# Will this change to a Trainium2 kernel pass its check?

The kernel runs 3 model parts in a row (tinystar, lstm, stablelm) on the 8 cores of one Trainium2 chip. It is written with Tile and Bass and kept as a source tree under src/, which a build step joins into one file. The check builds it, runs it in the instruction-level simulator with the race detector on, and compares the outputs with a reference. The source before the change passes.

## The change

~~~diff
--- a/src/late.py
+++ b/src/late.py
@@ -1,7 +1,7 @@
 from src.stablelm.layer import Attention
 from src.tinystar import handover
 LATE = """
-    d0 r0 d1 k2 w1  r1 p0 d2 k1  s r2 d3 b1 k1 b1  r3 o b4 d4 p2 b1  b4 r4 b4  b1 d5 b1 p3 b1  r5 d6 p4 y2-5
+    d0 r0 x1 d1 k2 w1  r1 x2 p0 d2 k1  s r2 d3 b1 k3 b1  r3 o b4 d4 p2 b1  b4 r4 b4  b1 d5 b1 p3 b1  r5 d6 p4 y2-5
     b4 r6 b5 d7 p5  r7 p6 v y5-7 c v b1 p7 b1
 """
 def late_layers(core, lstm, keys, angles, y0, outs):
@@ -12,6 +12,8 @@
             lstm.drive(int(value))
         elif kind == "r":
             lstm.step(int(value))
+        elif kind == "x":
+            lstm.receive(int(value))
         elif kind == "p":
             lstm.project(int(value))
         elif kind == "s":
--- a/src/lstm/layer.py
+++ b/src/lstm/layer.py
@@ -1,31 +1,35 @@
 from src.common.exchange import ToFirst, store_on_first
 from src.common.types import BF16, P
 from src.lstm.config import SEQS, STEPS
-from src.lstm.output import EARLY, order_inputs, own_inputs, project_rows, rows_on_first, share_rows, store_early_rows
+from src.lstm.output import EARLY, OwnInputs, project_rows, rows_on_first, share_rows, store_early_rows
 from src.lstm.state import turn_state
 from src.lstm.step import Gates, NextState
 class Lstm:
-    def __init__(self, core, loaded, xt):
-        self.core, self.xt = core, xt
+    def __init__(self, core, loaded, lstm_input):
+        self.core, self.input = core, lstm_input
         state, self.cell = turn_state(core, *loaded)
         self.states = {0: state}
         stream = core.stream
         self.w_in, self.w_back, self.w_o = stream.get("w_in"), stream.get("w_back"), stream.get("lstm_o")
-        self.x_mine, self.raws = own_inputs(core, xt)
+        self.own = OwnInputs(core, lstm_input)
+        self.own.load(0)
         self.rows = core.arena.tile("y1_mine", [SEQS, STEPS, P], BF16, name="y1_mine")
         self.gates, self.early, self.sent = {}, None, []
     def drive(self, t):
         self.gates[t] = Gates(self.core, t)
-        self.gates[t].drive(self.xt, self.w_in)
+        self.gates[t].drive(self.input, self.w_in)
     def step(self, t):
         following = NextState(self.core, t)
         self.gates[t].recur(self.states[t], self.w_back)
         self.cell, mine = self.gates[t].close(self.cell)
         self.states[t + 1] = following.share(mine)
     def project(self, t):
-        if t == 0:
-            order_inputs(self.core, self.x_mine, self.raws)
-        project_rows(self.core, t, self.x_mine, self.states[t + 1], self.w_o, self.rows[:, t, :])
+        if t < len(self.input.tiles):
+            self.own.order(t)
+        project_rows(self.core, t, self.own.tile, self.states[t + 1], self.w_o, self.rows[:, t, :])
+    def receive(self, part):
+        self.input.send(part)
+        self.own.load(part)
     def share(self):
         self.early = share_rows(self.core, self.rows[:, 0:EARLY, :], lambda: self.project(EARLY - 1))
     def open(self, first, stop):
--- a/src/lstm/output.py
+++ b/src/lstm/output.py
@@ -3,20 +3,20 @@
 from src.common.types import BF16, F32, P
 from src.lstm.config import KT, SEQS, STEPS
 EARLY = 2
-def own_inputs(core, xt):
-    mine = core.arena.tile("x_mine", [P, STEPS, SEQS], BF16, name="x_mine")
-    at, first, raws = 0, 0, []
-    for part in xt:
-        n = part.shape[-1] // 12
-        raw = core.arena.tile("x_raw", [P, 8, 12 * n], BF16, at=at, name=f"x_raw{first}")
-        core.nc.sync.dma_start(out=raw[:], in_=part[:, :, bass.ds(core.pid % 6, 1), :].squeeze(2))
-        raws.append((raw, first, n))
-        at, first = at + 192 * n, first + n
-    return mine, raws
-def order_inputs(core, mine, raws):
-    for raw, first, n in raws:
-        out = mine[:, first : first + n, :].rearrange("p t (c j) -> p t c j", c=8)
-        core.nc.vector.tensor_copy(out, raw[:].rearrange("p c (t j) -> p t c j", j=12))
+class OwnInputs:
+    def __init__(self, core, lstm_input):
+        self.core, self.input, self.raw = core, lstm_input, {}
+        self.tile = core.arena.tile("x_mine", [P, STEPS, SEQS], BF16, name="x_mine")
+    def load(self, part):
+        tile = self.input.tiles[part]
+        raw = self.core.arena.tile("x_raw", [P, 8, tile.shape[-1]], BF16, at=576 * part, name=f"x_raw{part}")
+        self.core.nc.sync.dma_start(out=raw[:], in_=tile[:, :, bass.ds(self.core.pid % 6, 1), :].squeeze(2))
+        self.raw[part] = raw
+    def order(self, part):
+        raw = self.raw[part]
+        first = sum(t.shape[-1] for t in self.input.tiles[:part]) // 12
+        out = self.tile[:, first : first + raw.shape[-1] // 12, :].rearrange("p t (c j) -> p t c j", c=8)
+        self.core.nc.vector.tensor_copy(out, raw[:].rearrange("p c (t j) -> p t c j", j=12))
 def project_rows(core, t, x_mine, state, w_o, out):
     nc = core.nc
     bank = core.arena.bank("rows", [SEQS, P], F32, name=f"y1_{t}_bank")
--- a/src/lstm/step.py
+++ b/src/lstm/step.py
@@ -2,9 +2,6 @@
 from src.common.types import ACT, ALU, BF16, F32, P
 from src.lstm.config import KT, SEQS
 I, F, G, O = range(4)
-def inputs(xt, t, k):
-    part, t = (xt[0], t) if t < 2 else (xt[1], t - 2)
-    return part[:, :, k % 6, 12 * t : 12 * (t + 1)]
 class Gates:
     def __init__(self, core, t):
         self.core, self.t = core, t
@@ -14,13 +11,13 @@
         return self.banks[gate // 2][:, gate % 2, :]
     def matmul(self, gate, lhsT, rhs, start=False, stop=False):
         self.core.nc.tensor.matmul(self.part(gate), lhsT, rhs, start=start, stop=stop, skip_group_check=True)
-    def drive(self, xt, w_in):
+    def drive(self, lstm_input, w_in):
         core = self.core
         ones = core.consts.ones[0:1, 0:SEQS]
         for gate in range(4):
             self.matmul(gate, core.rows_late.at("gates", P * gate, P), ones, start=gate % 2 == 0)
             for k in range(KT):
-                self.matmul(gate, w_in[:, k, gate, :], inputs(xt, self.t, k))
+                self.matmul(gate, w_in[:, k, gate, :], lstm_input.at(self.t, k))
     def recur(self, state, w_back):
         for gate in range(4):
             for k in range(KT):
--- a/src/schedule.py
+++ b/src/schedule.py
@@ -33,12 +33,12 @@
             core.rows_late = Rows(core, "rows_late", rows, core.nc.gpsimd)
             late.extend([lstm_state.load_state(core, ins), stablelm_weights.load_angles(core, ins)])
         keys = Keys(core, "turn_keys")
-        x, (xt, handover_exchange) = tinystar.run(core, x, load_rest, keys)
+        x, lstm_input = tinystar.run(core, x, load_rest, keys)
         loaded, angles = late
         y0 = handover.round_output(core, x)
-        handover.send_input(core, y0, handover_exchange)
+        lstm_input.send_first(y0)
         keys.role = "late"
         core.nc.scalar.preload_act_table(ACT.Exp)
-        keys.turn_groups(4)
-        late_layers(core, Lstm(core, loaded, xt), keys, angles, y0, outs)
+        keys.turn_groups(2)
+        late_layers(core, Lstm(core, loaded, lstm_input), keys, angles, y0, outs)
 
--- a/src/tinystar/handover.py
+++ b/src/tinystar/handover.py
@@ -1,31 +1,44 @@
 from src.common.exchange import Gather, ToFirst, store_on_first
 from src.common.types import BF16, P
 from src.tinystar.config import KT, TOKENS, WIDTH
-FIRST = 32
-SOON = 24
+FIRST, STEP = 32, 12
+PARTS = ((0, 2), (2, 5), (5, 8))
 def round_output(core, x):
     y0 = core.arena.tile("y0", [P, WIDTH], BF16, name="y0")
     core.nc.vector.tensor_copy(y0[:], x[:])
     return y0
-CUTS = ((FIRST, FIRST + SOON), (FIRST + SOON, TOKENS))
-def open_handover(core):
-    tiles, at = [], 0
-    for i, (lo, hi) in enumerate(CUTS):
-        tiles.append(core.arena.tile("xt", [P, 8, KT, hi - lo], BF16, at=at, name=f"xt{i}"))
-        at += 16 * KT * (hi - lo)
-    return tiles, Gather(core, [t[:].rearrange("p r k m -> p r (k m)") for t in tiles])
-def send_input(core, y0, exchange):
-    arena, eye, parts, at = core.arena, core.consts.eye, [], 0
-    bank = arena.bank("narrow", [P, KT, TOKENS], BF16, turn=0, name="y0t_bank")
-    for k in range(KT):
-        core.nc.tensor.transpose(bank[:, k, :], y0[:, k * P : (k + 1) * P], eye[:])
-    for i, (lo, hi) in enumerate(CUTS):
-        packed = arena.tile("y0t", [P, KT, hi - lo], BF16, at=at, name=f"y0t{i}")
-        core.nc.vector.tensor_copy(packed[:], bank[:, :, lo:hi])
-        parts.append(packed[:].rearrange("p k m -> p (k m)"))
-        at += 2 * KT * (hi - lo)
-    marks = exchange.send(parts, "R p f -> S p R f")
-    core.stream.open("xt", marks[1])
+class Input:
+    def __init__(self, core):
+        self.core, self.tiles, self.packed, at = core, [], [], 0
+        for first, stop in PARTS:
+            n = STEP * (stop - first)
+            self.tiles.append(core.arena.tile("xt", [P, 8, KT, n], BF16, at=at, name=f"xt{first}"))
+            at += 16 * KT * n
+        self.exchange = self.gather(0)
+    def gather(self, part):
+        return Gather(self.core, [self.tiles[part][:].rearrange("p r k m -> p r (k m)")])
+    def send_first(self, y0):
+        arena, eye, at = self.core.arena, self.core.consts.eye, 0
+        bank = arena.bank("narrow", [P, KT, TOKENS], BF16, turn=0, name="y0t_bank")
+        for k in range(KT):
+            self.core.nc.tensor.transpose(bank[:, k, :], y0[:, k * P : (k + 1) * P], eye[:])
+        for first, stop in PARTS:
+            lo, hi = FIRST + STEP * first, FIRST + STEP * stop
+            packed = arena.tile("y0t", [P, KT, hi - lo], BF16, at=at, name=f"y0t{first}")
+            self.core.nc.vector.tensor_copy(packed[:], bank[:, :, lo:hi])
+            self.packed.append(packed)
+            at += 512
+            if first == 0:
+                self.core.stream.open("xt", self.send(0, self.exchange))
+    def send(self, part, exchange=None):
+        exchange = exchange or self.gather(part)
+        (mark,) = exchange.send([self.packed[part][:].rearrange("p k m -> p (k m)")], "R p f -> S p R f")
+        return mark
+    def part_of(self, t):
+        return next((i, t - first) for i, (first, stop) in enumerate(PARTS) if t < stop)
+    def at(self, t, k):
+        part, place = self.part_of(t)
+        return self.tiles[part][:, :, k % KT, STEP * place : STEP * (place + 1)]
 def send_output(core, y0):
     rows = core.nc.dram_tensor("y0_first", [8 * P, WIDTH], BF16)
     slots = rows[:, :].rearrange("(m c) d -> c m d", c=8)
--- a/src/tinystar/layer.py
+++ b/src/tinystar/layer.py
@@ -3,7 +3,7 @@
 from src.common.exchange import Gather
 from src.tinystar.attend import Attention
 from src.tinystar.config import HEAD, HEADS, LAYERS, TOKENS, WIDTH
-from src.tinystar.handover import open_handover
+from src.tinystar.handover import Input
 from src.tinystar.project import keys_and_values, normed, queries
 from src.tinystar.ffn import feed_forward
 from src.tinystar.output import attention_output
@@ -48,7 +48,7 @@
         mix = attention.run()
         attention_output(core, i, x, mix)
         if i == LAYERS - 1:
-            handover = open_handover(core)
+            lstm_input = Input(core)
         if i:
             keys.turn_groups(1, "SS")
         h = normed(core, x, i, "g_m", "b_m", f"m{i}")
@@ -56,5 +56,5 @@
         if i == 0:
             core.stable_gains.turn("total")
         keys.turn_groups(1 + i, "SS")
-    return x, handover
+    return x, lstm_input
 
~~~

## Review

The change splits the xt exchange into three parts and sends two of them later from late_layers. Which files does src/ hold, so that the exchange, arena and stream code can be located?

~~~text
$ wc -l src/*
    1 src/NAME
  206 src/build.py
   24 src/common/arena.py
   47 src/common/consts.py
   24 src/common/core.py
   50 src/common/exchange.py
    7 src/common/matmul.py
   14 src/common/norm.py
    7 src/common/order.py
   21 src/common/pipe.py
   36 src/common/plan.py
    2 src/common/ring.py
   58 src/common/stream.py
   21 src/common/transpose.py
    9 src/common/types.py
   33 src/common/vectors.py
   37 src/late.py
   21 src/loads.py
    4 src/lstm/config.py
   43 src/lstm/layer.py
   43 src/lstm/output.py
   10 src/lstm/plan.py
   27 src/lstm/state.py
   54 src/lstm/step.py
   18 src/lstm/weights.py
   19 src/main.py
   43 src/schedule.py
   42 src/stablelm/cache.py
   12 src/stablelm/config.py
   51 src/stablelm/layer.py
   36 src/stablelm/mix.py
   32 src/stablelm/output.py
   40 src/stablelm/plan.py
   80 src/stablelm/project.py
   22 src/stablelm/scores.py
   48 src/stablelm/softmax.py
   23 src/stablelm/weights.py
  113 src/tinystar/attend.py
   14 src/tinystar/config.py
   55 src/tinystar/ffn.py
   35 src/tinystar/handover.py
   59 src/tinystar/layer.py
   12 src/tinystar/output.py
   24 src/tinystar/plan.py
   46 src/tinystar/project.py
   26 src/tinystar/weights.py
 1649 total
~~~

The listing shows the source files, among them src/common/exchange.py with 50 lines. How does Gather allocate its semaphores, and which waits guard the remote writes?

~~~text
$ cat -n src/common/exchange.py | sed -n '1,50p'
1	from concourse import mybir
2	from concourse.libnrt import ArmIdentity, PhysicalAddress, logical_to_physical_core_id
3	from concourse.replica_groups import get_dma_mask_from_physical
4	from src.common.types import CORES, GROUP
5	class Gather:
6	    def __init__(self, core, outs, stream=None):
7	        self.outs, self.local_inc = outs, core.nc.gpsimd.remote_dma_broadcast_local_sem_inc
8	        self.manager = core.tc.collective(replica_groups=GROUP, shared_outs=outs, sems=2 * len(outs), stream=stream)
9	        self.collective = self.manager.__enter__()
10	    def send(self, parts, pattern, sizes=None):
11	        cc, sent = self.collective, []
12	        for recv, local, out, mine in zip(cc.sems[::2], cc.sems[1::2], self.outs, parts):
13	            form = dict(repeat=pattern, sizes=sizes, local_sem=local)
14	            sent.append((recv, cc.remote_dma_broadcast_einops(out, mine, remote_sem=recv, **form), out))
15	            cc.wait_inc(local, self.local_inc, acquire_for_writing=[mine])
16	        marks = [cc.wait_inc(recv, inc, acquire=[out]) for recv, inc, out in sent]
17	        self.manager.__exit__(None, None, None)
18	        return marks
19	def route_to_first(arm):
20	    rank = arm.logical % CORES
21	    phys = logical_to_physical_core_id(arm.logical - rank, arm.node_id_4)
22	    first = PhysicalAddress.from_phys(phys, arm.node_id_4)
23	    return rank, first.pnc, first.rid, get_dma_mask_from_physical(arm.pa.phys, first.phys)
24	def arriving_on_first():
25	    sums = {}
26	    for k in range(128):
27	        rank, _, _, mask = route_to_first(arm := ArmIdentity(k, n=128))
28	        sums.setdefault(arm.logical - rank, []).append(bin(mask).count("1"))
29	    (total,) = {sum(counts) for counts in sums.values()}
30	    return total
31	class ToFirst:
32	    def __init__(self, core, slots):
33	        self.core, self.slots, ties_none = core, slots, dict(stream="first", alternate_barrier_sems=True)
34	        outs = [out for out, _ in slots]
35	        self.manager = core.tc.collective(replica_groups=GROUP, shared_outs=outs, sems=2 * len(outs), **ties_none)
36	        self.collective = self.manager.__enter__()
37	    def send(self, parts):
38	        cc = self.collective
39	        for arm in self.core.tc.SwitchCoreId([mybir.EngineType.Pool], n=128):
40	            rank, pid, routing_id, mask = route_to_first(arm)
41	            route = dict(pid=pid, routing_id=routing_id, dma_engine_mask=mask)
42	            for (_, slot), mine, recv, sent in zip(self.slots, parts, cc.sems[::2], cc.sems[1::2]):
43	                cc.remote_dma(slot(rank), mine, remote_sem=recv, local_sem=sent, **route)
44	                cc.wait_inc(sent, bin(mask).count("1"), acquire_for_writing=[mine])
45	            if rank == 0:
46	                for (out, _), recv in zip(self.slots, cc.sems[::2]):
47	                    cc.wait_inc(recv, arriving_on_first(), acquire=[out])
48	        self.manager.__exit__(None, None, None)
49	def store_on_first(core, engine, out, source):
50	    engine.dma_start(out=out, in_=source, cond=core.pid < 1)
~~~

Gather takes two semaphores per output, and sends with acquire_for_writing on its source. The listing also names src/stablelm/plan.py with 40 lines. Which spots and bytes does it declare, and which are shared, x_raw among them?

~~~text
$ cat -n src/stablelm/plan.py | sed -n '1,40p'
1	FIXED = [("stable_gains_rows", 2048)]
2	WORK = [
3	    ("y0", 1536),
4	    ("values", 8192),
5	    ("sx", 2048),
6	    ("query_blocks", 2048),
7	    ("v_new", 512),
8	    ("scores", 2048),
9	    ("top", 256),
10	    ("spread_max", 512),
11	]
12	SHARED = {"x_raw": "query_blocks", "y2_mine": "v_new", "smix": "spread_max"}
13	WEIGHTS = {"sk": 0, "sv": 8192, "so": 55296, "sq": 63488}
14	GAP, GAP_BYTES = 16384, 20480
15	EARLY = [
16	    ("sxn", 2048),
17	    ("sh", 4096),
18	    ("qk", 2048),
19	    ("turning", 1024),
20	    ("product", 1024),
21	    ("sq", 512),
22	    ("angles_cast", 64),
23	]
24	LATE = [
25	    ("shifted", 2048),
26	    ("weight_blocks", 4096),
27	    ("new_diagonal", 1024),
28	    ("srec", 2048),
29	    ("smix_half", 2048),
30	    ("sx_mine", 512),
31	    ("smix_all", 4096),
32	    ("y2", 4096),
33	]
34	BANKS = {"late": (5, 1, 2), "qkv": (5, 2, 1), "odd": (7, 1, 1)}
35	def values_spot(group):
36	    if group < 2:
37	        return "values", 4096 * group
38	    if group < 4:
39	        return "ring", WEIGHTS["sq"] + 4096 * (group - 2)
40	    return ("ring", 4096 * (group - 4)) if group < 8 else ("keys", 4096 * (group - 8))
~~~

The stablelm plan puts x_raw in query_blocks. The change puts the sends of parts 1 and 2 into late_layers in src/late.py. How do the letters in LATE map to calls, and in which order do those calls come?

~~~text
$ cat -n src/late.py | sed -n '1,37p'
1	from src.stablelm.layer import Attention
2	from src.tinystar import handover
3	LATE = """
4	    d0 r0 d1 k2 w1  r1 p0 d2 k1  s r2 d3 b1 k1 b1  r3 o b4 d4 p2 b1  b4 r4 b4  b1 d5 b1 p3 b1  r5 d6 p4 y2-5
5	    b4 r6 b5 d7 p5  r7 p6 v y5-7 c v b1 p7 b1
6	"""
7	def late_layers(core, lstm, keys, angles, y0, outs):
8	    attention = kept = None
9	    for piece in LATE.split():
10	        kind, _, value = piece[0], None, piece[1:]
11	        if kind == "d":
12	            lstm.drive(int(value))
13	        elif kind == "r":
14	            lstm.step(int(value))
15	        elif kind == "p":
16	            lstm.project(int(value))
17	        elif kind == "s":
18	            lstm.share()
19	            attention = Attention(core, keys, angles, lstm.early, lambda: lstm.open(7, 8))
20	        elif kind == "k":
21	            keys.turn_groups(int(value), "SS" if attention else "VS")
22	        elif kind == "b":
23	            attention.emit(int(value))
24	        elif kind == "w":
25	            core.warm(int(value), "odd")
26	        elif kind == "o":
27	            kept = handover.send_output(core, y0)
28	        elif kind == "c":
29	            lstm.store_early(outs[1])
30	            handover.store_output(core, kept, outs[0])
31	        elif kind == "y":
32	            first, stop = value.split("-")
33	            lstm.send(int(first), int(stop))
34	        elif kind == "v":
35	            lstm.store(outs[1])
36	    attention.store(outs[2])
37	    lstm.store(outs[1])
~~~

The stablelm plan shows x_raw and query_blocks on the same bytes, and the listing names src/stablelm/project.py with 80 lines. Where is the query_blocks tile made?

~~~text
$ cat -n src/stablelm/project.py | sed -n '1,80p'
1	from src.common.matmul import accumulate
2	from src.common.norm import normalize
3	from src.common.types import ACT, ALU, BF16, F32, P, X
4	from src.stablelm.config import BLOCKS, EPS, HEAD, HEADS, MINE, ROTARY, SEQS, UNIQUE
5	def take_rows(core, rows):
6	    x = core.arena.tile("sx", [P, UNIQUE], BF16, name="sx")
7	    core.nc.scalar.copy(x[96:P, :].rearrange("s (r u) -> s r u", r=8), rows[0:32, :, 1, :])
8	    core.nc.vector.tensor_copy(x[0:96, :].rearrange("s (r u) -> s r u", r=8), rows[:, :, 0, :])
9	    core.warm_on(x[:, 0:512], 6, "odd")
10	    return x
11	def normed(core, x):
12	    xn = core.arena.tile("sxn", [P, UNIQUE], BF16, name="sxn")
13	    normalize(core, xn[:], x[:], UNIQUE, EPS, "s", chunk=512)
14	    return xn
15	def turned(core, xn):
16	    arena, nc = core.arena, core.nc
17	    h = arena.tile("sh", [P, 2, BLOCKS, SEQS], BF16, name="sh")
18	    view = xn[:].rearrange("t (p k) -> t k p", k=BLOCKS)
19	    banks = [arena.bank("late", [P, BLOCKS // 2, SEQS], BF16, turn=j, name=f"sh_bank{j}") for j in range(2)]
20	    for k in range(BLOCKS):
21	        nc.tensor.transpose(banks[k // 4][:, k % 4, :], view[:, k, :], core.consts.eye[:])
22	    for a in range(2):
23	        for k in range(BLOCKS // 2):
24	            for j in (k, k + 4):
25	                source, out = banks[j // 4][:, j % 4, :], h[:, a, j, :]
26	                gain, bias = core.stable_gains.at("g", a, j), core.stable_gains.at("b", a, j)
27	                if j < 4 or (j == 4 and a == 0):
28	                    nc.vector.tensor_scalar(out, source, gain, bias, ALU.mult, ALU.add)
29	                else:
30	                    nc.scalar.activation(out, source, ACT.Identity, bias=bias, scale=gain)
31	    return h
32	def queries_keys_values(core, h):
33	    bank = core.arena.bank("qkv", [P, 3, MINE], F32, name="sqkv_bank")
34	    ones = core.consts.ones[0:1, 0:SEQS]
35	    for i, name in enumerate(("q", "k", "v")):
36	        w = core.stream.get(f"s{name}")
37	        order = [(a, k) for a in range(2) for k in (0, 4, 1, 5, 2, 6, 3, 7)]
38	        pairs = [(h[:, a, k, :], w[:, BLOCKS * a + k, :]) for a, k in order]
39	        accumulate(core.nc, bank[:, i, :], pairs + [(ones, core.rows_late.at(f"s_b_{name}", 0, MINE))])
40	        yield
41	    return bank
42	def rotated(core, bank, angles):
43	    arena, nc = core.arena, core.nc
44	    qk = arena.tile("qk", [P, 2 * HEADS, HEAD], F32, name="qk")
45	    source = bank[:, 0:2, :].rearrange("b i (h e) -> b (i h) e", e=HEAD)
46	    nc.scalar.copy(qk[:, :, 2 * ROTARY :], source[:, :, 2 * ROTARY :])
47	    shape = [P, 2 * HEADS, ROTARY]
48	    cos, sin = (angles[:, i, :].unsqueeze(1).to_broadcast(shape) for i in range(2))
49	    lo, hi = source[:, :, 0:ROTARY], source[:, :, ROTARY : 2 * ROTARY]
50	    part = lambda i: arena.tile("turning", shape, F32, at=256 * i, name=f"turning{i}")
51	    a, b, c, d = (part(i) for i in range(4))
52	    nc.vector.tensor_tensor(a[:], lo, cos, ALU.mult)
53	    nc.vector.tensor_tensor(b[:], hi, sin, ALU.mult)
54	    nc.vector.tensor_tensor(c[:], hi, cos, ALU.mult)
55	    nc.vector.tensor_tensor(d[:], lo, sin, ALU.mult)
56	    nc.vector.tensor_tensor(qk[:, :, 0:ROTARY], a[:], b[:], ALU.subtract)
57	    nc.vector.tensor_tensor(qk[:, :, ROTARY : 2 * ROTARY], c[:], d[:], ALU.add)
58	    return qk
59	def new_scores(core, qk):
60	    arena, nc = core.arena, core.nc
61	    product = arena.tile("product", [P, HEADS, HEAD], F32, name="product")
62	    nc.vector.tensor_tensor(product[:], qk[:, 0:HEADS, :], qk[:, HEADS:, :], ALU.mult)
63	    out = arena.tile("small", [P, HEADS], F32, at=384, name="new_scores")
64	    nc.vector.tensor_reduce(out[:], product[:], X, ALU.add)
65	    return out
66	def turned_queries(core, qk):
67	    arena, nc = core.arena, core.nc
68	    out = arena.tile("query_blocks", [P, 2, 2, 2, SEQS], BF16, name="query_blocks")
69	    nc.gpsimd.memset(out[:], 0.0)
70	    q = arena.tile("sq", [P, MINE], BF16, name="sq")
71	    nc.vector.tensor_copy(q[:].rearrange("b (h e) -> b h e", e=HEAD), qk[:, 0:HEADS, :])
72	    bank = arena.bank("odd", [P, 2, SEQS], BF16, name="sq_bank")
73	    for i in range(2):
74	        nc.tensor.transpose(bank[:, i, :], q[:, i * P : (i + 1) * P], core.consts.eye[:])
75	    for half in range(2):
76	        for par in range(2):
77	            target = out[half * HEAD : (half + 1) * HEAD, half, :, par, :]
78	            source = bank[par * HEAD : (par + 1) * HEAD, :, :]
79	            (nc.vector.tensor_copy if par else nc.scalar.copy)(target, source)
80	    return out
~~~

The tile query_blocks is made in turned_queries, at src/stablelm/project.py line 68. LATE emits b pieces through attention.emit. Which phases does each emitted piece of src/stablelm/layer.py run, in order?

~~~text
$ cat -n src/stablelm/layer.py | sed -n '1,51p'
1	from src.common.types import BF16, P
2	from src.stablelm import mix as mixing
3	from src.stablelm import project, softmax
4	from src.stablelm.config import MINE
5	from src.stablelm.scores import scores
6	from src.stablelm.output import MixExchange, output, own_rows, store_output
7	from src.stablelm.weights import cast_angles
8	class Attention:
9	    def __init__(self, core, keys, angles, rows, open_last):
10	        self.core, self.rows = core, None
11	        self.pieces = task(self, core, keys, angles, rows, open_last)
12	    def emit(self, n=1):
13	        for _ in range(n):
14	            next(self.pieces)
15	    def store(self, out):
16	        store_output(self.core, self.rows, out)
17	def task(layer, core, keys, angles, rows, open_last):
18	    arena, nc = core.arena, core.nc
19	    angles = cast_angles(core, angles)
20	    x = project.take_rows(core, rows)
21	    xn = project.normed(core, x)
22	    yield
23	    h = project.turned(core, xn)
24	    yield
25	    bank = yield from project.queries_keys_values(core, h)
26	    qk = project.rotated(core, bank, angles)
27	    v_new = arena.tile("v_new", [P, MINE], BF16, name="v_new")
28	    nc.vector.tensor_copy(v_new[:], bank[:, 2, :])
29	    new = project.new_scores(core, qk)
30	    yield
31	    queries = project.turned_queries(core, qk)
32	    own = own_rows(core, x)
33	    yield
34	    s = yield from scores(core, keys, queries)
35	    weights = softmax.cleared_weights(core)
36	    top = softmax.tops(core, s)
37	    yield
38	    negative, wide = softmax.maxima(core, top, new)
39	    yield
40	    spread = softmax.spread_maxima(core, wide)
41	    softmax.cache_weights(core, s, spread, weights)
42	    diagonal = softmax.new_weights(core, new, negative)
43	    yield
44	    exchange = MixExchange(core)
45	    mix = yield from mixing.mixed(core, weights, diagonal, v_new, exchange.open)
46	    every = exchange.send(mix)
47	    yield
48	    layer.rows, send = output(core, own, every, open_last)
49	    yield
50	    send()
51	    yield
~~~

The order is x0 in p0, x1 in share's p1, x2 in p2, and query_blocks first comes in the seventh piece, after p2, so x_raw is read before that tile is made. Where does the library define collective, its barriers and wait_inc?

~~~text
$ grep -rnE 'def collective|alternate_barrier_sems|barrier_sem|def remote_dma_broadcast_einops|def wait_inc|acquire_for_writing' lib/concourse
(library or docs, not printed)
~~~

The order above leaves the own inputs and the shared rows open. When does src/lstm/output.py's share_rows call project(1)?

~~~text
$ cat -n src/lstm/output.py | sed -n '1,43p'
1	from concourse import bass
2	from src.common.exchange import Gather
3	from src.common.types import BF16, F32, P
4	from src.lstm.config import KT, SEQS, STEPS
5	EARLY = 2
6	def own_inputs(core, xt):
7	    mine = core.arena.tile("x_mine", [P, STEPS, SEQS], BF16, name="x_mine")
8	    at, first, raws = 0, 0, []
9	    for part in xt:
10	        n = part.shape[-1] // 12
11	        raw = core.arena.tile("x_raw", [P, 8, 12 * n], BF16, at=at, name=f"x_raw{first}")
12	        core.nc.sync.dma_start(out=raw[:], in_=part[:, :, bass.ds(core.pid % 6, 1), :].squeeze(2))
13	        raws.append((raw, first, n))
14	        at, first = at + 192 * n, first + n
15	    return mine, raws
16	def order_inputs(core, mine, raws):
17	    for raw, first, n in raws:
18	        out = mine[:, first : first + n, :].rearrange("p t (c j) -> p t c j", c=8)
19	        core.nc.vector.tensor_copy(out, raw[:].rearrange("p c (t j) -> p t c j", j=12))
20	def project_rows(core, t, x_mine, state, w_o, out):
21	    nc = core.nc
22	    bank = core.arena.bank("rows", [SEQS, P], F32, name=f"y1_{t}_bank")
23	    nc.tensor.matmul(bank[:], x_mine[:, t, :], core.consts.eye[:], start=True, stop=False)
24	    nc.tensor.matmul(bank[:], core.consts.ones[0:1, 0:SEQS], core.rows_late.at("lstm_b_o", 0, P), start=False, stop=False)
25	    for k in range(KT):
26	        nc.tensor.matmul(bank[:], state[:, k, :], w_o[:, k, :], start=False, stop=k == KT - 1)
27	    nc.vector.tensor_copy(out, bank[:])
28	def share_rows(core, mine, fill):
29	    rows = core.arena.tile("y1", [SEQS, 8, EARLY, P], BF16, name="y1_early")
30	    exchange = Gather(core, [rows[:].rearrange("s r t u -> s r (t u)")], "rows")
31	    fill()
32	    flat = mine.rearrange("s t u -> s (t u)")
33	    (mark,) = exchange.send([flat], "R (c j) f -> S (j c) R f", sizes={"c": 8})
34	    core.stream.open("rows", mark)
35	    return rows
36	def store_early_rows(core, rows, out):
37	    for t in range(EARLY):
38	        step = out[SEQS * t : SEQS * (t + 1), :].rearrange("s (r u) -> s r u", u=P)
39	        core.nc.sync.dma_start(out=step, in_=rows[:, :, t, :])
40	def rows_on_first(core, first, stop):
41	    rows = core.nc.dram_tensor(f"y1_from{first}", [SEQS * (stop - first), 8 * P], BF16)
42	    slots = rows[:, :].rearrange("(t j c) (r u) -> r c j t u", j=12, c=8, u=P)
43	    return rows, (rows[:, :], lambda rank: slots[rank])
~~~

The src lines show project(1) filled between opening and sending the rows Gather. The grep pointed to lib/concourse/tile.py lines 727 to 801 for wait_inc. What order does wait_inc give between the tile accesses, the ready signal and the next use of the slot?

~~~text
$ cat -n lib/concourse/tile.py | sed -n '727,806p'
(library or docs, not printed)
~~~

The same grep showed lib/concourse/bass.py line 1303 onward on sets taken in turn. Where in lib/concourse/tile.py are a collective's stream, key, slot and ready signal handled?

~~~text
$ grep -rnE 'def (_?[a-z_]*(ready|slot|stream|barrier|collective)[a-z_]*)|stream is None|SETS_IN_TURN|in_flight|ring_key' lib/concourse/tile.py
(library or docs, not printed)
~~~

The same grep put _collective_alloc at line 2324 of lib/concourse/tile.py. Which waits does a new collective's ready signal take for shared slots?

~~~text
$ cat -n lib/concourse/tile.py | sed -n '2395,2474p'
(library or docs, not printed)
~~~

In tile.py a ready signal waits for the arrivals announced earlier on the slots it takes, except on slots that the previous collective settled. The wait_inc text named shared SBUF write blocks: xt2 and xt5 place peers 6*36*2=432 bytes apart, no multiple of 32. What size is that block, and what happens when two senders share one?

~~~text
$ grep -rnE '[Ww]rite block|partial write|read-modify-write|SBUF_WRITE|WRITE_BLOCK|32-byte|32 bytes|32 B' docs
(library or docs, not printed)
~~~

The docs grep did not show the size of the write block; it showed a 32-byte SBUF alignment row for DMA transposes and no rule on two senders in one block. That point stays open. Does the changed kernel pass its check?

## Verdict

1. The change splits xt into three Gathers; x1 goes before d1 and x2 before d2, while the first drives that read their tiles are d2 and d5. Each send names its packed source for writing in wait_inc (exchange.py line 15).
2. x_raw shares bytes with query_blocks. order(0), order(1) and order(2) run at p0, in s and at p2; query_blocks comes in piece seven, after p2. The x_raw parts end at 384, 1152 and 1728 of 2048 bytes.
3. Steps 0-1, 2-4 and 5-7 of x_mine are ordered before their projections.
4. The three Gathers share one token, and a ready signal waits for the arrivals announced earlier on the slots it takes, except on slots that the previous collective settled (tile.py lines 2422-2425), so reused counts are likely safe; the number of slots was not read.
5. Open, and the heaviest risk: peers write xt2 and xt5 432 bytes apart, no multiple of 32, where the old strides 288 and 864 were multiples. No line read makes two senders in one block a race. It is weighed as likely harmless, so the kernel likely passes.

Forecast: passes.

## The check

~~~text
tile_stack_tinystar_lstm_stablelm.py: 44 modules, 1504 lines
Relative error of output 0 in the simulator: 4.516e-03
Relative error of output 1 in the simulator: 4.788e-03
Relative error of output 2 in the simulator: 5.884e-03
1 passed
~~~

## What the pass rests on

The changed kernel passed all three outputs. The order under test is x1, which fills xt2, before d2, the first drive that reads steps 2 to 4. Does lib/concourse/tile.py itself refuse a read of a tile that nothing has written yet in trace order?

~~~text
$ grep -rnE 'never written|unwritten|uninitialized|before it is written|no writer|not been written|read before' lib/concourse
(library or docs, not printed)
~~~

The grep showed an uninitialized-read check of the simulator, on by default in bass_interp_rust.pyi line 462, and no line where tile.py refuses such a read; whether the build refuses it stays open. How does the check end when x1 comes behind d2 in LATE?

The position of x1 before d2 in LATE guards the drives' reads of xt2: Lstm.receive(1) traces the send whose wait_inc acquires that tile, so the matmuls of drive(2) traced later wait for the peers' bytes. With x1 behind d2, those matmuls precede the announcement and have no arrival to wait for. They should read bytes of xt2 that still belong to an earlier tensor. Part 1 is still loaded before order(1) in s.

~~~diff
--- a/src/late.py
+++ b/src/late.py
@@ -1,7 +1,7 @@
 from src.stablelm.layer import Attention
 from src.tinystar import handover
 LATE = """
-    d0 r0 x1 d1 k2 w1  r1 x2 p0 d2 k1  s r2 d3 b1 k3 b1  r3 o b4 d4 p2 b1  b4 r4 b4  b1 d5 b1 p3 b1  r5 d6 p4 y2-5
+    d0 r0 d1 k2 w1  r1 x2 p0 d2 x1 k1  s r2 d3 b1 k3 b1  r3 o b4 d4 p2 b1  b4 r4 b4  b1 d5 b1 p3 b1  r5 d6 p4 y2-5
     b4 r6 b5 d7 p5  r7 p6 v y5-7 c v b1 p7 b1
 """
 def late_layers(core, lstm, keys, angles, y0, outs):
~~~

The run likely stops with a bad read: a tensor-engine matmul of drive(2) reads xt2 while its bytes are uninitialized or last written through another tensor, reported as potentially conflicting.

~~~text
tile_stack_tinystar_lstm_stablelm.py: 44 modules, 1504 lines
E   concourse.bass_interp.WorkerFailure: Worker process crashed during simulation: 1 (exit code 1), 2 (exit code 1), 3 (exit code 1), 4 (exit code 1), 5 (exit code 1), 6 (exit code 1), 7 (exit code 1), 8 (exit code 1)
E   Worker 1 raised RuntimeError: Attempt to read data for sbuf tensor xt2_1514 (id: 143) accessed memory that's potentially conflicting with
E     - kt1_219 (debug: Some(OpDebugInfo(OpDebugInfoData { op_name: None, tensorizer_id: None, filename: Some("tile_stack_tinystar_lstm_stablelm.py"), lineno: Some(133), bass_funcname: Some("common_arena__Arena.tile"), kernel_name: Some("test_tile_stack_tinystar_lstm_stablelm:timed_kernel"), 
E     - vo_220 (debug: Some(OpDebugInfo(OpDebugInfoData { op_name: None, tensorizer_id: None, filename: Some("tile_stack_tinystar_lstm_stablelm.py"), lineno: Some(133), bass_funcname: Some("common_arena__Arena.tile"), kernel_name: Some("test_tile_stack_tinystar_lstm_stablelm:timed_kernel"), 
E    [len(self.mem_ids) = 322]
E   caused by RuntimeError: in instruction I-2371: OpDebugInfo(OpDebugInfoData { op_name: None, tensorizer_id: None, filename: Some("tile_stack_tinystar_lstm_stablelm.py"), lineno: Some(1042), bass_funcname: Some("lstm_step__Gates.matmul"), kernel_name: Some("test_tile_stack_tinystar_lstm_stablelm:timed_kernel"), 
E   (The other workers' errors are in this exception's `raised`, and on stderr.)
1 failed
~~~

## Why

In src/late.py, x1 stands before d2 and x2 before d5, the first drives that read xt2 and xt5. Lstm.receive calls Input.send, and Gather.send in src/common/exchange.py names the filled tile in the acquire of its wait_inc, so the matmuls traced later wait for the arrivals. With x1 moved behind d2, all eight workers raised; worker 1's error, in Gates.matmul, was a read of xt2 potentially conflicting with kt1 and vo. That run bears out the place of x1 alone: the runs do not isolate the place of x2, the y0t and x_raw bytes, the slots or the 432-byte stride of the peers' parts. In these runs the kernel held where the send filling each xt tile was traced before the first drive reading it, and failed where one drive came first.

Read before the verdict: src/common/exchange.py:1-50, src/stablelm/plan.py:1-40, src/late.py:1-37, src/stablelm/project.py:1-80, src/stablelm/layer.py:1-51, src/lstm/output.py:1-43, lib/concourse/tile.py:727-806, lib/concourse/tile.py:2395-2474.
